# Will this change to a Trainium2 kernel pass its check?

The kernel runs 3 model parts in a row (fnetl, yuan, dsdec) on the 8 cores of one Trainium2 chip. It is written with Tile and Bass and kept as a source tree under src/, which a build step joins into one file. The check builds it, runs it in the instruction-level simulator with the race detector on, and compares the outputs with a reference. The source before the change passes.

## The change

~~~diff
--- a/src/dsdec/stage_enter.py
+++ b/src/dsdec/stage_enter.py
@@ -3,6 +3,7 @@
     nc, a, pe, act, dve = kit.nc, kit.arena, kit.pe, kit.act, kit.dve
     with kit.section("dsdec_enter") as s:
         half = KD // 2
+        kit.warm(s, 4, 3)
         for part in range(2):
             total = a.bank(part, 192)
             for r in range(8):
--- a/src/schedule.py
+++ b/src/schedule.py
@@ -54,10 +54,10 @@
 def dsdec(kit):
     nc, a, send = kit.nc, kit.arena, kit.exchange.send
     stage_cache.prepare_weights(kit)
+    stage_cache.turn_sequence(kit, 1)
     stage_enter.run(kit)
     stage_queries.run(kit)
     send(scatter(a["QS"][:], a["GQ"][:]))
-    stage_cache.turn_sequence(kit, 1)
     stage_cache.turn_sequence(kit, 2)
     stage_attend.run(kit)
     send(scatter(a["CS"][:], a["GC"][:]))
--- a/src/yuan/attend.py
+++ b/src/yuan/attend.py
@@ -103,16 +103,22 @@
     p.values_leave(1, full[1], dve, nc.vector)
     p.values_leave(2, full[2], dve, nc.vector)
     act.hold(nc.tensor, heads[0].raised[1])
-    turned = heads[0].turned_leave(heads[0].turn(), act, nc.scalar)
+    kit.warm(s, 5, 1)
+    full = heads[0].turn()
+    turned = heads[0].turned_leave(full, act, nc.scalar)
     heads[1].normalise()
+    kit.warm(s, 0, 0.6)
     act.hold(nc.tensor, turned)
     for line, count in p.values_out:
         line.hold(nc.tensor, count)
     mixed = heads[0].mix()
-    turned = heads[1].turned_leave(heads[1].turn(), dve, nc.vector)
+    full = heads[1].turn()
+    turned = heads[1].turned_leave(full, dve, nc.vector)
+    kit.warm(s, 0, 0.6)
     pe.hold(nc.scalar, mixed)
     act.tick(nc.scalar.copy(a["MIX"][:, 0, :], a.bank(MIXED[0], T)))
     dve.hold(nc.tensor, turned)
     pe.hold(nc.scalar, heads[1].mix())
+    kit.warm(s, 0, 0.4)
     return act.tick(nc.scalar.copy(a["MIX"][:, 1, :], a.bank(MIXED[1], T)))
 
--- a/src/yuan/stage_attention.py
+++ b/src/yuan/stage_attention.py
@@ -5,7 +5,7 @@
 def run(kit):
     nc, a, pe, act, dve = kit.nc, kit.arena, kit.pe, kit.act, kit.dve
     with kit.section("yuan_attention") as s:
-        kit.warm(s, 7, 5)
+        kit.warm(s, 7, 8)
         mixed = attend.run(kit, s)
         kit.stream.feed(until="WDN", after=(pe, 2))
         act.hold(nc.tensor, mixed)
--- a/src/yuan/stage_ffn.py
+++ b/src/yuan/stage_ffn.py
@@ -10,7 +10,7 @@
         parts = [a[f"IN{part}"][:].rearrange("p r (k t) -> p r k t", k=KD // 2) for part in range(2)]
         made = []
         pool.tick(zero_tail(nc.gpsimd, a["HID"]))
-        kit.warm(s, 7, 5)
+        kit.warm(s, 7, 7)
         def products(m, part):
             first, count = FT[m]
             for k in range(KD // 2):
~~~

## Review

The diff adds or enlarges calls of kit.warm and moves turn_sequence(kit, 1) before stage_enter. This search asks where warm and turn_sequence are defined and which calls of warm exist in src/.

~~~text
$ grep -rnE 'warm|turn_sequence' src
src/schedule.py:60:    stage_cache.turn_sequence(kit, 1)
src/schedule.py:61:    stage_cache.turn_sequence(kit, 2)
src/common/kit.py:20:    def warm(self, s, bank, microseconds):
src/fnetl/stage_ffn.py:82:        kit.warm(s, BIAS_BANK - 1, 5)
src/fnetl/stage_norm.py:15:        kit.warm(s, 3, 5)
src/dsdec/stage_cache.py:50:def turn_sequence(kit, b):
src/dsdec/stage_ffn.py:11:        kit.warm(s, 5, 4)
src/dsdec/stage_finish.py:7:        kit.warm(s, 4, 4)
src/yuan/stage_ffn.py:13:        kit.warm(s, 7, 5)
src/yuan/stage_attention.py:8:        kit.warm(s, 7, 5)
src/yuan/stage_norm.py:13:        kit.warm(s, 4, 5)
~~~

The search placed warm at src/common/kit.py line 20 and turn_sequence at src/dsdec/stage_cache.py line 50, and listed the existing warm calls. This read asks what warm writes, into which bank, and whether it waits or ticks.

~~~text
$ cat -n src/common/kit.py | sed -n '1,80p'
1	from src.common.arena import Arena
2	from src.common.exchange import Exchange
3	from src.common.lines import Line
4	from src.common.section import Section
5	from src.common.stream import Stream
6	class Kit:
7	    def __init__(self, tc, ins, outs):
8	        self.tc, self.nc, self.ins, self.outs = tc, tc.nc, ins, outs
9	        nc = tc.nc
10	        self.pe = Line(tc, nc.tensor, "pe")
11	        self.act = Line(tc, nc.scalar, "act")
12	        self.dve = Line(tc, nc.vector, "dve")
13	        self.pool = Line(tc, nc.gpsimd, "pool")
14	        self.lines = (self.pe, self.act, self.dve, self.pool)
15	        self.arena = Arena(nc)
16	        self.stream = Stream(tc)
17	        self.exchange = Exchange(tc)
18	    def section(self, name):
19	        return Section(self, name)
20	    def warm(self, s, bank, microseconds):
21	        nc, zero = self.nc, self.arena["ZERO"]
22	        for _ in range(round(microseconds / 0.11)):
23	            ins = nc.tensor.matmul(self.arena.bank(bank, 256), zero[:, :128], zero[:], start=True, stop=True)
24	        self.pe.tick(ins)
25	        s.ends(self.pe, zero)
~~~

The search placed turn_sequence at src/dsdec/stage_cache.py line 50, which the diff moves ahead of stage_enter. This read asks which tiles, banks, waits and ticks that function uses.

~~~text
$ cat -n src/dsdec/stage_cache.py | sed -n '1,80p'
1	from concourse import mybir
2	from src.common.constants import IDENT, TURN_D
3	from src.common.layout import cols
4	from src.common.stream import Load
5	from src.dsdec.config import KC, TILES
6	ALU, BF = mybir.AluOpType, mybir.dt.bfloat16
7	def turn_tiles(kit, banks, jobs):
8	    nc, a, pe = kit.nc, kit.arena, kit.pe
9	    left = []
10	    for n, (dst, tiles, rows) in enumerate(jobs):
11	        if n >= len(banks):
12	            line, count = left[n - len(banks)]
13	            line.hold(nc.tensor, count)
14	        width = 128 * len(tiles)
15	        out = a.bank(banks[n % len(banks)], width, rows=rows, dtype=BF)
16	        for j, tile in enumerate(tiles):
17	            ins = nc.tensor.transpose(out[:, 128 * j : 128 * j + 128], tile, a["CB"][:, :128])
18	        line, engine = (kit.dve, nc.vector) if n % 2 else (kit.act, nc.scalar)
19	        copy = nc.vector.tensor_copy if n % 2 else nc.scalar.copy
20	        pe.hold(engine, pe.tick(ins))
21	        left.append((line, line.tick(copy(dst, out))))
22	def prepare_weights(kit):
23	    nc, a, pe, act, dve = kit.nc, kit.arena, kit.pe, kit.act, kit.dve
24	    with kit.section("dsdec_prepare") as s:
25	        nc.vector.memset(a["M3S"][:], 0.0)
26	        nc.vector.memset(a["QP"][:], 0.0)
27	        dve.tick(nc.vector.memset(a["QS"][:], 0.0))
28	        s.ends(dve, a["QS"])
29	        turn = nc.vector.tensor_scalar_mul(a["M3"][:64, 64:128], a["CB"][:64, TURN_D : TURN_D + 64], a["TURN3"][:64, 1:2])
30	        dve.tick(turn)
31	        dve.chain()
32	        m3, cos = a["M3"][:64, 0:64], a["TURN3"][:64, 0:1]
33	        rotation = nc.vector.scalar_tensor_tensor(m3, a["CB"][:64, IDENT : IDENT + 64], cos, a["M3"][:64, 64:128], ALU.mult, ALU.add)
34	        dve.hold(nc.scalar, dve.tick(rotation))
35	        kit.stream.aside(nc.scalar, [Load("M3S", a["M3S"], a["M3S"][8:72, :], m3)])
36	        s.at(kit.stream.side, kit.stream.side_count, (a["M3"],))
37	        jobs = [(a["WUKT"][:, h, :], [a["WUK"][:, k, 128 * h : 128 * h + 128] for k in range(KC)], 128) for h in range(2)]
38	        turn_tiles(kit, (0, 1, 2, 3), jobs + sequence_jobs(kit, 0))
39	        s.last()
40	        s.ends(pe, *a.get("WUK", "LAT", "ROT", "CB"))
41	        s.ends(act, *a.get("WUKT", "LATT", "ROTT"))
42	        s.ends(dve, *a.get("WUKT", "LATT", "ROTT", "QP", "M3", "M3S", "TURN3"))
43	        s.ends_all(pe, act, dve)
44	def sequence_jobs(kit, b):
45	    a, jobs = kit.arena, []
46	    for k in range(KC):
47	        tiles = [a["LAT"][:, b, t, cols(k)] for t in range(TILES)]
48	        jobs.append((a["LATT"][:, k, b, :], tiles, 128))
49	    return jobs + [(a["ROTT"][:64, b, :], [a["ROT"][:, b, t, :] for t in range(TILES)], 64)]
50	def turn_sequence(kit, b):
51	    a, pe, act, dve = kit.arena, kit.pe, kit.act, kit.dve
52	    with kit.section(f"dsdec_turn{b}") as s:
53	        turn_tiles(kit, (0, 1, 2, 3), sequence_jobs(kit, b))
54	        s.last()
55	        s.ends(pe, *a.get("LAT", "ROT", "CB"))
56	        s.ends(act, *a.get("LATT", "ROTT"))
57	        s.ends(dve, *a.get("LATT", "ROTT"))
58	        s.ends_all(pe, act, dve)
~~~

warm writes 256 columns of the named bank from ZERO, ticks pe once, ends ZERO on pe, and holds nothing; turn_sequence uses banks 0 to 3, and the holds in turn_tiles are on ticks of its own jobs. This read asks how the section class handles ends, last and ends_all.

~~~text
$ cat -n src/common/section.py | sed -n '1,80p'
1	class Section:
2	    def __init__(self, kit, name):
3	        self.kit, self.done = kit, {}
4	        self.guard = kit.tc.tile_critical(name=name, done=self.done)
5	    def __enter__(self):
6	        for line in self.kit.lines:
7	            line.n = 0
8	        self.kit.arena.touched.clear()
9	        self.kit.arena.used.clear()
10	        self.kit.stream.enter(self)
11	        self.guard.__enter__()
12	        return self
13	    def ends(self, line, *tensors):
14	        self.at(line.sem, line.n, tensors)
15	    def ends_all(self, *lines):
16	        for line in lines:
17	            self.ends(line, *(self.kit.arena.banks[i] for i in sorted(self.kit.arena.touched)))
18	    def at(self, sem, value, tensors):
19	        self.done.setdefault((sem, value), []).extend(t[:] for t in tensors)
20	    def last(self):
21	        for line in self.kit.lines:
22	            if line.n:
23	                line.chain()
24	                line.tick(line.engine.nop())
25	                self.at(line.sem, line.n, ())
26	    def __exit__(self, *exc):
27	        listed = {t.name for tensors in self.done.values() for t in tensors}
28	        missing = {name for name in self.kit.arena.used if self.kit.arena.placed[name].name not in listed}
29	        assert exc[0] or not missing, f"done= leaves out {sorted(missing)}: the section would drain"
30	        for line in self.kit.lines:
31	            assert exc[0] or not line.n or (line.sem, line.n) in self.done, "last() is missing"
32	        return self.guard.__exit__(*exc)
~~~

The diff adds four warm calls to src/yuan/attend.py on banks 5 and 0. This read asks which banks the heads use there, and what waits precede their reads and overwrites.

~~~text
$ cat -n src/yuan/attend.py | sed -n '1,80p'
1	from concourse import mybir
2	from src.common.constants import CAUSAL
3	from src.yuan.config import T, TT
4	from src.yuan.project import Projection, keys, queries
5	ACTF, ALU, AX = mybir.ActivationFunctionType, mybir.AluOpType, mybir.AxisListType
6	SCORES = ((4, 5, 6), (7, 0, 1))
7	TURNED, MIXED = (5, 6), (2, 3)
8	STARTS = (0, 320, 520)
9	class Head:
10	    def __init__(self, kit, head):
11	        self.kit, self.head = kit, head
12	        stat = kit.arena["STAT"][:, 16 + 16 * head : 32 + 16 * head]
13	        self.low, self.total, self.rate = (stat[:, 3 * j : 3 * j + 3] for j in range(3))
14	        self.scored, self.found, self.raised, self.scaled = [], [], [], []
15	    def weights(self, i):
16	        first, rows = TT[i]
17	        return self.kit.arena["P"][:rows, self.head, i, : first + rows]
18	    def score(self):
19	        kit, nc, a = self.kit, self.kit.nc, self.kit.arena
20	        k, q, ident = keys(kit, self.head), queries(kit, self.head), a["CB"]
21	        for i, (first, rows) in enumerate(TT):
22	            s = a.bank(SCORES[self.head][i], first + rows, rows=rows)
23	            nc.tensor.matmul(s, q[:, first : first + rows], k[:, : first + rows], start=True, stop=False)
24	            causal = ident[:rows, CAUSAL : CAUSAL + rows]
25	            ins = nc.tensor.matmul(s[:, first : first + rows], ident[:rows, :rows], causal, start=False, stop=True)
26	            self.scored.append(kit.pe.tick(ins))
27	    def maxima(self):
28	        kit, nc = self.kit, self.kit.nc
29	        for i, (first, rows) in enumerate(TT):
30	            kit.pe.hold(nc.vector, self.scored[i])
31	            s = kit.arena.bank(SCORES[self.head][i], first + rows, rows=rows)
32	            self.found.append(kit.dve.tick(nc.vector.tensor_reduce(self.low[:rows, i : i + 1], s, AX.X, ALU.max, negate=True)))
33	    def exponentials(self):
34	        kit, nc = self.kit, self.kit.nc
35	        for i, (first, rows) in enumerate(TT):
36	            kit.dve.hold(nc.scalar, self.found[i])
37	            s = kit.arena.bank(SCORES[self.head][i], first + rows, rows=rows)
38	            ins = nc.scalar.activation(
39	                self.weights(i), s, ACTF.Exp, bias=self.low[:rows, i : i + 1], accum_out=self.total[:rows, i : i + 1]
40	            )
41	            self.raised.append(kit.act.tick(ins))
42	    def normalise(self):
43	        kit, nc = self.kit, self.kit.nc
44	        for i, (_, rows) in enumerate(TT):
45	            kit.act.hold(nc.vector, self.raised[i])
46	            kit.dve.tick(nc.vector.reciprocal(self.rate[:rows, i : i + 1], self.total[:rows, i : i + 1]))
47	        for i, (_, rows) in enumerate(TT):
48	            kit.dve.hold(nc.vector, kit.dve.n - 2 + i if i == 0 else kit.dve.n)
49	            w = self.weights(i)
50	            self.scaled.append(kit.dve.tick(nc.vector.tensor_scalar_mul(w, w, self.rate[:rows, i : i + 1])))
51	    def turn(self):
52	        kit, nc, a = self.kit, self.kit.nc, self.kit.arena
53	        flat = a.bank(TURNED[self.head], 600, dtype=mybir.dt.bfloat16)
54	        for i, (first, rows) in enumerate(TT):
55	            kit.dve.hold(nc.tensor, self.scaled[i])
56	            for j in range(i + 1):
57	                at, cols = STARTS[j] + first - TT[j][0], TT[j][1]
58	                block = a["P"][:rows, self.head, i, TT[j][0] : TT[j][0] + cols]
59	                ins = nc.tensor.transpose(flat[:cols, at : at + rows], block, a["CB"][:rows, :rows])
60	        return kit.pe.tick(ins)
61	    def turned_leave(self, full, line, engine):
62	        kit, a = self.kit, self.kit.arena
63	        copy = kit.nc.scalar.copy if line is kit.act else kit.nc.vector.tensor_copy
64	        flat = a.bank(TURNED[self.head], 600, dtype=mybir.dt.bfloat16)
65	        kit.pe.hold(engine, full)
66	        for j, (first, rows) in enumerate(TT):
67	            ins = copy(a["PTT"][:rows, self.head, j, : T - first], flat[:rows, STARTS[j] : STARTS[j] + T - first])
68	        return line.tick(ins)
69	    def mix(self):
70	        a, out = self.kit.arena, self.kit.arena.bank(MIXED[self.head], T)
71	        for j, (first, rows) in enumerate(TT):
72	            v = a["V"][:rows, j, 128 * self.head : 128 * self.head + 128]
73	            ins = self.kit.nc.tensor.matmul(out[:, first:], v, a["PTT"][:rows, self.head, j, : T - first], start=j == 0, stop=j == 2)
74	        return self.kit.pe.tick(ins)
75	def run(kit, s):
76	    nc, a, pe, act, dve = kit.nc, kit.arena, kit.pe, kit.act, kit.dve
77	    p, heads = Projection(kit), [Head(kit, 0), Head(kit, 1)]
78	    p.raw(0)
79	    p.raw(1)
80	    p.turn(0)
~~~

This read asks how run orders its waits around the lines where the diff inserts the warm calls.

~~~text
$ cat -n src/yuan/attend.py | sed -n '80,130p'
80	    p.turn(0)
81	    p.raw(2)
82	    p.turn(1)
83	    p.raw(3)
84	    s.ends(pe, *a.get("GZ", "WK", "WQ"))
85	    p.turn(2)
86	    act.hold(nc.tensor, p.turned[1])
87	    heads[0].score()
88	    heads[0].maxima()
89	    heads[0].exponentials()
90	    p.turn(3)
91	    act.hold(nc.tensor, p.turned[3])
92	    dve.hold(nc.tensor, p.products[3])
93	    heads[1].score()
94	    heads[1].maxima()
95	    kit.pool.hold(nc.tensor, p.by_block)
96	    full = [p.values(0), p.values(1)]
97	    act.hold(nc.tensor, heads[0].raised[0])
98	    full.append(p.values(2))
99	    s.ends(pe, *a.get("GZC", "WV"))
100	    heads[0].normalise()
101	    heads[1].exponentials()
102	    p.values_leave(0, full[0], act, nc.scalar)
103	    p.values_leave(1, full[1], dve, nc.vector)
104	    p.values_leave(2, full[2], dve, nc.vector)
105	    act.hold(nc.tensor, heads[0].raised[1])
106	    turned = heads[0].turned_leave(heads[0].turn(), act, nc.scalar)
107	    heads[1].normalise()
108	    act.hold(nc.tensor, turned)
109	    for line, count in p.values_out:
110	        line.hold(nc.tensor, count)
111	    mixed = heads[0].mix()
112	    turned = heads[1].turned_leave(heads[1].turn(), dve, nc.vector)
113	    pe.hold(nc.scalar, mixed)
114	    act.tick(nc.scalar.copy(a["MIX"][:, 0, :], a.bank(MIXED[0], T)))
115	    dve.hold(nc.tensor, turned)
116	    pe.hold(nc.scalar, heads[1].mix())
117	    return act.tick(nc.scalar.copy(a["MIX"][:, 1, :], a.bank(MIXED[1], T)))
~~~

The diff puts kit.warm(s, 4, 3) at the head of src/dsdec/stage_enter.py. This read asks which banks and waits that stage uses and whether its first instructions depend on a pe count.

~~~text
$ cat -n src/dsdec/stage_enter.py | sed -n '1,60p'
1	from src.dsdec.config import KD
2	def run(kit):
3	    nc, a, pe, act, dve = kit.nc, kit.arena, kit.pe, kit.act, kit.dve
4	    with kit.section("dsdec_enter") as s:
5	        half = KD // 2
6	        for part in range(2):
7	            total = a.bank(part, 192)
8	            for r in range(8):
9	                ins = nc.tensor.matmul(total, a["CB"][:, :128], a[f"GX{part}"][:, r, :], start=r == 0, stop=r == 7)
10	            line, engine = (act, nc.scalar) if part else (dve, nc.vector)
11	            copy = nc.scalar.copy if part else nc.vector.tensor_copy
12	            pe.hold(engine, pe.tick(ins))
13	            s.ends(pe, a[f"GX{part}"])
14	            x = a["X3T"][:, half * part : half * part + half, :]
15	            line.tick(copy(x, total.rearrange("p (m t) -> p m t", m=half)))
16	            s.ends(line, a["X3T"])
17	        kit.stream.feed(20, after=(pe, pe.n))
18	        s.last()
19	        s.ends(pe, a["CB"])
20	        s.ends_all(pe, act, dve)
~~~

In src/yuan/attend.py head 1 scores bank 0 (line 6), read by maxima and exponentials; line 108 holds act only after the new bank 0 warm. This read asks which banks values and turn use in project.py and which waits they carry.

~~~text
$ cat -n src/yuan/project.py | sed -n '1,80p'
1	from concourse import mybir
2	from src.common.constants import TURN_Y
3	from src.yuan.config import KZ, SCALE, T, TT
4	MULT = mybir.AluOpType.mult
5	ORDER = (("WK", 0), ("WQ", 0), ("WK", 1), ("WQ", 1))
6	RAW, TURNED, VALUES = (0, 1), (2, 3), (2, 3, 4)
7	class Projection:
8	    def __init__(self, kit):
9	        self.kit, a = kit, kit.arena
10	        self.z = a["GZ"][:].rearrange("p r (k t) -> p r k t", k=KZ)
11	        self.products, self.turns, self.turned, self.values_out = [], [], [], []
12	        by_block = a["GZC"][:].rearrange("p k (r t) -> p k r t", r=8)
13	        self.by_block = kit.pool.tick(kit.nc.gpsimd.tensor_copy(by_block, self.z.rearrange("p r k t -> p k r t")))
14	    def raw(self, j):
15	        kit, (name, head) = self.kit, ORDER[j]
16	        nc, a, pe, dve = kit.nc, kit.arena, kit.pe, kit.dve
17	        if j >= 2:
18	            dve.hold(nc.tensor, self.products[j - 2])
19	        out = a.bank(RAW[j % 2], T)
20	        for k in range(KZ):
21	            w = a[name][:, k, 128 * head : 128 * head + 128]
22	            ins = nc.tensor.matmul(out, w, self.z[:, :, k, :], start=k == 0, stop=k == KZ - 1)
23	        pe.hold(nc.vector, pe.tick(ins))
24	        if j >= 2:
25	            pe.hold(nc.vector, self.turns[j - 2])
26	        ab = a["AB"][:, j % 2]
27	        nc.vector.tensor_tensor(ab[:, 0, :], out, a["COS2"][:], MULT)
28	        self.products.append(dve.tick(nc.vector.tensor_tensor(ab[:, 1, :], out, a["SIN2"][:], MULT)))
29	    def turn(self, j):
30	        kit = self.kit
31	        nc, a, pe, act, dve = kit.nc, kit.arena, kit.pe, kit.act, kit.dve
32	        if j >= 2:
33	            act.hold(nc.tensor, self.turned[j - 2])
34	        dve.hold(nc.tensor, self.products[j])
35	        out, ab = a.bank(TURNED[j % 2], T), a["AB"][:, j % 2]
36	        nc.tensor.matmul(out, a["CB"][:, :128], ab[:, 0, :], start=True, stop=False)
37	        ins = nc.tensor.matmul(out, a["CB"][:, TURN_Y : TURN_Y + 128], ab[:, 1, :], start=False, stop=True)
38	        self.turns.append(pe.tick(ins))
39	        pe.hold(nc.scalar, self.turns[j])
40	        scale = SCALE if ORDER[j][0] == "WQ" else 1.0
41	        self.turned.append(act.tick(nc.scalar.mul(a["QK"][:, j, :], out, scale)))
42	    def values(self, i):
43	        kit, (first, count) = self.kit, TT[i]
44	        out = kit.arena.bank(VALUES[i], 256, rows=count)
45	        for k in range(KZ):
46	            z = kit.arena["GZC"][:, k, first : first + count]
47	            ins = kit.nc.tensor.matmul(out, z, kit.arena["WV"][:, k, :], start=k == 0, stop=k == KZ - 1)
48	        return kit.pe.tick(ins)
49	    def values_leave(self, i, full, line, engine):
50	        kit, count = self.kit, TT[i][1]
51	        copy = kit.nc.scalar.copy if line is kit.act else kit.nc.vector.tensor_copy
52	        kit.pe.hold(engine, full)
53	        self.values_out.append((line, line.tick(copy(kit.arena["V"][:count, i, :], kit.arena.bank(VALUES[i], 256, rows=count)))))
54	def keys(kit, head):
55	    return kit.arena["QK"][:, ORDER.index(("WK", head)), :]
56	def queries(kit, head):
57	    return kit.arena["QK"][:, ORDER.index(("WQ", head)), :]
~~~

project.py puts values in banks 2, 3 and 4, and tensor's holds on values_out (attend.py 109-110) come after the warm. The moved turn_sequence(kit, 1) reads LAT and ROT and writes LATT and ROTT, as src/dsdec/stage_cache.py shows. This search asks where those tiles are placed and who else touches them.

~~~text
$ grep -rnE '"(LAT|ROT|LATT|ROTT)"|LAT ROT' src
src/common/plan.py:98:    "LATT": ("B", 0, (128, 4, 3, 1024), bf),
src/common/plan.py:99:    "ROTT": ("B", 24576, (128, 3, 1024), bf),
src/common/plan.py:102:    "LAT": ("F", 0, (128, 3, 8, 512), bf),
src/common/plan.py:103:    "ROT": ("F", 24576, (128, 3, 8, 64), bf),
src/dsdec/stage_cache.py:40:        s.ends(pe, *a.get("WUK", "LAT", "ROT", "CB"))
src/dsdec/stage_cache.py:41:        s.ends(act, *a.get("WUKT", "LATT", "ROTT"))
src/dsdec/stage_cache.py:42:        s.ends(dve, *a.get("WUKT", "LATT", "ROTT", "QP", "M3", "M3S", "TURN3"))
src/dsdec/stage_cache.py:47:        tiles = [a["LAT"][:, b, t, cols(k)] for t in range(TILES)]
src/dsdec/stage_cache.py:48:        jobs.append((a["LATT"][:, k, b, :], tiles, 128))
src/dsdec/stage_cache.py:49:    return jobs + [(a["ROTT"][:64, b, :], [a["ROT"][:, b, t, :] for t in range(TILES)], 64)]
src/dsdec/stage_cache.py:55:        s.ends(pe, *a.get("LAT", "ROT", "CB"))
src/dsdec/stage_cache.py:56:        s.ends(act, *a.get("LATT", "ROTT"))
src/dsdec/stage_cache.py:57:        s.ends(dve, *a.get("LATT", "ROTT"))
src/dsdec/stage_attend.py:13:            q, keys = (a["QP"][:, k, b, :], a["LATT"][:, k, b, cols]) if k < KC else (a["QP"][:64, k, b, :], a["ROTT"][:64, b, cols])
src/dsdec/stage_attend.py:72:                p, lat = prt[:, t, 32 * b : 32 * b + 32], a["LAT"][:, b, t, :]
src/dsdec/stage_attend.py:105:        s.ends(pe, *a.get("QP", "LATT", "ROTT", "GQ", "CB", "LNB", "M3S", "LNT", "PR", "PD", "PRT", "LAT", "CTX"))
src/dsdec/loads.py:8:        out += [Load("LAT", a["LAT"], a["LAT"][:, b, t : t + 4], whole[:, t : t + 4]) for t in (0, 4)]
src/dsdec/loads.py:10:    return out + [Load("ROT", a["ROT"], a["ROT"][:], rot)]
~~~

This search asks in which stages each stream.feed and stream.aside stands, and with what bounds.

~~~text
$ grep -rnE 'stream\.(feed|aside|plan|side)' src
src/schedule.py:23:    kit.stream.plan(fnetl_loads.plan(kit), yuan_loads.plan(kit), dsdec_loads.plan(kit))
src/common/constants.py:42:    kit.stream.aside(engine, loads + extra)
src/fnetl/stage_rows.py:14:        kit.stream.feed(until="WK")
src/fnetl/stage_ffn.py:83:        kit.stream.feed(until="WV", after=(pe, 2))
src/fnetl/stage_ffn.py:84:        kit.stream.feed(24)
src/fnetl/stage_norm.py:17:        kit.stream.feed(16, after=(pe, full[1]))
src/dsdec/stage_enter.py:17:        kit.stream.feed(20, after=(pe, pe.n))
src/dsdec/stage_cache.py:35:        kit.stream.aside(nc.scalar, [Load("M3S", a["M3S"], a["M3S"][8:72, :], m3)])
src/dsdec/stage_cache.py:36:        s.at(kit.stream.side, kit.stream.side_count, (a["M3"],))
src/dsdec/stage_attend.py:86:        kit.stream.feed(until="WD3", after=(pe, counts[0]))
src/yuan/stage_ffn.py:26:                kit.stream.feed(until="WO3", after=(pe, pe.tick(ins)))
src/yuan/stage_ffn.py:42:        kit.stream.feed(32, after=(pe, full))
src/yuan/stage_attention.py:10:        kit.stream.feed(until="WDN", after=(pe, 2))
~~~

The search for LAT listed src/dsdec/loads.py lines 8 and 10 as the loads of LAT and ROT. This read asks in which order the loads of dsdec stand, and where LAT for sequence 1 comes among them.

~~~text
$ cat -n src/dsdec/loads.py | sed -n '1,60p'
1	from src.common import layout
2	from src.common.stream import Load
3	from src.dsdec.config import HID, KC, MINE, TILES
4	def cache(kit):
5	    a, ins, out = kit.arena, kit.ins, []
6	    for b in range(MINE):
7	        whole = ins["dsdec_lat_past"][b].rearrange("(p t) c -> p t c", t=TILES)
8	        out += [Load("LAT", a["LAT"], a["LAT"][:, b, t : t + 4], whole[:, t : t + 4]) for t in (0, 4)]
9	    rot = ins["dsdec_rot_past"][:, :, :].rearrange("b (p t) c -> p b t c", t=TILES)
10	    return out + [Load("ROT", a["ROT"], a["ROT"][:], rot)]
11	def angles(kit):
12	    t, out = kit.arena["TURN3"], []
13	    for c, name in enumerate(("dsdec_cos", "dsdec_sin")):
14	        out += [Load("TURN3", t, t[32 * h : 32 * h + 32, c : c + 1], kit.ins[name][:, :].rearrange("o e -> e o")) for h in range(2)]
15	    return out
16	def latent(kit, place, name):
17	    return Load(place, kit.arena[place], kit.arena[place][:], kit.ins[name][:, :, :].rearrange("(k p) h e -> p k (h e)", k=KC))
18	def plan(kit):
19	    a, ins, out = kit.arena, kit.ins, angles(kit) + cache(kit)
20	    out += [latent(kit, "WUK", "dsdec_w_uk"), latent(kit, "WUV", "dsdec_w_uv")]
21	    out += layout.load(kit, "WQ3", "dsdec_w_q") + layout.load(kit, "WKV", "dsdec_w_kv")
22	    out.append(Load("GCR", a["GCR"], a["GCR"][:, :], ins["dsdec_g_c"][:].unsqueeze(0).to_broadcast([3, 512])))
23	    src = ins["dsdec_w_o"]
24	    out += [Load("WO3", a["WO3"], a["WO3"][:, h, :], src[128 * h : 128 * h + 128, :]) for h in range(2)]
25	    gate, up = layout.load(kit, "WG3", "dsdec_w_gate", 4), layout.load(kit, "WU3", "dsdec_w_up", 4)
26	    for pair in zip(gate, up):
27	        out += pair
28	    wd, src = a["WDN"], ins["dsdec_w_down"]
29	    out += [Load("WD3", wd, wd[:, k, :], src[128 * k : 128 * k + 128, :]) for k in range(5)]
30	    return out + [Load("WD3", wd, wd[: HID - 640, 5, :], src[640:HID, :])]
~~~

The feed search showed src/yuan/stage_ffn.py feeding until WO3, after the LAT loads. The first bank 0 warm in src/yuan/attend.py seems to have no wait on head 1's exponentials. This read asks for TT, hence the columns of bank 0.

~~~text
$ cat -n src/yuan/config.py | sed -n '1,40p'
1	T, D, F, HEADS, E = 320, 2048, 5504, 16, 128
2	ROWS = T // 8
3	KD = D // 128
4	KZ = KD // 2
5	MY_HEADS = HEADS // 8
6	HID = F // 8
7	FT = [(128 * m, min(128, HID - 128 * m)) for m in range(6)]
8	TT = [(0, 120), (120, 120), (240, 80)]
9	LATE = 16
10	SCALE = 0.088388348
11	ALL = ("core_a", "core_b", "hbm")
12	SPEC = {
13	    "yuan_w_q": (None, ALL),
14	    "yuan_w_k": (None, ALL),
15	    "yuan_w_v": (None, ALL),
16	    "yuan_w_o": (ALL, None),
17	    "yuan_w_gate": (None, ALL),
18	    "yuan_w_up": (None, ALL),
19	    "yuan_w_down": (ALL, None),
20	}
~~~

TT gives blocks 120, 120, 80. Remaining question for the check: does the unguarded bank 0 warm in src/yuan/attend.py get reported?

## Verdict

1. The change adds or lengthens warm matmuls, which hold nothing (kit.py 20-25), and moves turn_sequence(kit, 1) ahead of stage_enter.
2. Move: LAT and ROT precede WO3 in dsdec/loads.py and are fed by yuan/stage_ffn.py 26; banks 0 to 3 are listed by ends_all (stage_cache.py 58). Closed.
3. Bank 4 in dsdec_enter is listed by stage_enter.py 20. Closed.
4. Counts: stage_attention.py 10 uses pe 2, reached before the new ticks; stage_enter.py 17 uses pe.n as it stands there, which counts the new warm's tick too. Longer bank 7 warms keep their place. Closed.
5. Bank 5 warm: attend.py 105 holds raised[1] of head 0, and line 36 makes that exponential follow its maximum. Closed.
6. First bank 0 warm: SCORES (line 6) puts head 1, block 1 there; the scalar engine's exponential (lines 37-41, called at 101) reads columns 0 to 239, inside the warm's 256. Before, line 108 held turned, a later act tick, ahead of mix. The warm now stands before that hold. Tensor's holds between head 1's scores (line 93) and the warm are by_block, head 0's raised[0] and raised[1], and head 0's scaled, which the vector engine makes without waiting for head 1's exponentials. VALUES (2, 3, 4) adds no bank 0 wait.
7. That overwrite has no order after the read, so a data race is likely reported. Later bank 0 warms follow line 108.

Forecast: data race.

## The check

~~~text
tile_stack_fnetl_yuan_dsdec.py: 41 modules, 1753 lines
E   concourse.bass_interp.WorkerRaceCondition: Worker process crashed during simulation: 1 (exit code 1), 2 (exit code 1), 3 (exit code 1), 4 (exit code 1), 5 (exit code 1), 6 (exit code 1), 7 (exit code 1), 8 (exit code 1)
E   Worker 1 raised bass_rust.PsumBankConflict: PSUM bank conflict (core 0): PE WRITE(bank0) and the earlier Activation READ(bank0) both use PSUM bank 0, partitions 0-31, and nothing orders them: the earlier instruction is Activation instruction #83 and engine PE is only synchronized with Activation instructions through #81. Two engines may not access one 2048-byte PSUM bank within the same 32-partition quadrant at the same time, reads included and whether or not their bytes overlap (here partitions 0-119 on Activation and 0-127 on PE): the bank is one single-ported RAM per partition and the hardware does not arbitrate. On trn2 the NEFF runs to completion and NRT reports TRAINIUM_NC_ERROR_TYPE_PSUM_COLLISION (NRT_EXEC_COMPLETED_WITH_ERR, code 1004), a colliding read can return corrupted data and a colliding Activation or DVE write is mostly dropped; measured for every pairing of a PE write, an Activation read or write and a DVE read or write in one block, clean across quadrants and across banks. Order the two with a semaphore wait, or put them on different banks. (neuron-cc's schedul
E   Prior Instruction I-1501 : ACT Activation wait:S[line_pe]>=36 out=[dt.bfloat16@timed_kernel/P_1434_set+1280:[[1920, 120], [1, 240]], dt.float32@timed_kernel/STAT_503_set+36:[[64, 120], [1, 1]]] in=[dt.float32@bank0_set:[[512, 120], [1, 240]], dt.float32@timed_kernel/STAT_503_set+33:[[64, 120], [1, 1]], 1, 0] func=ActivationFunctionType.Exp  update:S[line_act]++1 layer=timed_kernel
E   Current Instruction I-1547 :  PE Matmult out=[dt.float32@bank0_set:[[512, 128], [1, 256]]] in=[dt.bfloat16@timed_kernel/ZERO_175_set:[[256, 128], [1, 256]], dt.bfloat16@timed_kernel/ZERO_175_set:[[256, 128], [1, 128]]] start_tensor_calc=True stop_tensor_calc=True tile_size=(128, 128) tile_position=(0, 0)  layer=timed_kernel
E   Prior READ AP: PhysicalAccessPattern(ap=[[512, 120], [1, 240]], offset=0, dtype=dt.float32, dynamic_ap_info=None, memref='bank0', memsetref='bank0_set', shape_register=None, bass_ap=None)
E   Current WRITE AP: PhysicalAccessPattern(ap=[[512, 128], [1, 256]], offset=0, dtype=dt.float32, dynamic_ap_info=None, memref='bank0', memsetref='bank0_set', shape_register=None, bass_ap=None)
E   Prior Instruction Traceback:
E     File "test_sim_stack_fnetl_yuan_dsdec.py", line 1161, in test_tile_stack_fnetl_yuan_dsdec
E       _rtest()
E     File "test_sim_stack_fnetl_yuan_dsdec.py", line 867, in test_tile_stack_fnetl_yuan_dsdec
E       _ret = tile_stack_fnetl_yuan_dsdec_kernel(tc, ins, outs)
E     File "src/main.py:5, in tile_stack_fnetl_yuan_dsdec_kernel
E       schedule__run(tc, ins, outs)
E     File "src/schedule.py:25, in schedule__run
E       schedule__yuan(kit)
E     File "src/schedule.py:45, in schedule__yuan
E       yuan_stage_attention__run(kit)
E     File "src/yuan/stage_attention.py:9, in yuan_stage_attention__run
E       mixed = yuan_attend__run(kit, s)
E     File "src/yuan/attend.py:101, in yuan_attend__run
E       heads[1].exponentials()
E     File "src/yuan/attend.py:38, in exponentials
E       ins = nc.scalar.activation(
E   Current Instruction Traceback:
E     File "test_sim_stack_fnetl_yuan_dsdec.py", line 1161, in test_tile_stack_fnetl_yuan_dsdec
E       _rtest()
E     File "test_sim_stack_fnetl_yuan_dsdec.py", line 867, in test_tile_stack_fnetl_yuan_dsdec
E       _ret = tile_stack_fnetl_yuan_dsdec_kernel(tc, ins, outs)
E     File "src/main.py:5, in tile_stack_fnetl_yuan_dsdec_kernel
E       schedule__run(tc, ins, outs)
E     File "src/schedule.py:25, in schedule__run
E       schedule__yuan(kit)
E     File "src/schedule.py:45, in schedule__yuan
E       yuan_stage_attention__run(kit)
E     File "src/yuan/stage_attention.py:9, in yuan_stage_attention__run
E       mixed = yuan_attend__run(kit, s)
E     File "src/yuan/attend.py:110, in yuan_attend__run
E       kit.warm(s, 0, 0.6)
E     File "src/common/kit.py:23, in warm
E       ins = nc.tensor.matmul(self.arena.bank(bank, 256), zero[:, :128], zero[:], start=True, stop=True)
E   (The other workers' errors are in this exception's `raised`, and on stderr.)
1 failed
~~~

## Finding the cause

The check answered the question: it reports the bank 0 warm at src/yuan/attend.py 110 against head 1's exponential. Question for this run: does that warm pass on bank 6, head 0's third score bank, which was read before turned[3]?

The message is PsumBankConflict on bank 0: the PE write at attend.py 110 (kit.warm(s, 0, 0.6), added by the change) against the earlier Activation read #83, the exponential of head 1, block 1, called at line 101. PE knows Activation only through #81. SCORES places that block in bank 0, and the hold on turned, a later act tick, comes after the warm. Bank 6 can take this warm: head 0's third exponential read it before the scalar engine made turned[3], which tensor holds ahead of heads[1].score(), and that exponential itself waited for the vector engine's maximum. The next writer of bank 6 is heads[1].turn(), on the same engine and after the warm. The two later bank 0 warms follow the hold on turned.

~~~diff
--- a/src/yuan/attend.py
+++ b/src/yuan/attend.py
@@ -107,7 +107,7 @@
     full = heads[0].turn()
     turned = heads[0].turned_leave(full, act, nc.scalar)
     heads[1].normalise()
-    kit.warm(s, 0, 0.6)
+    kit.warm(s, 6, 0.6)
     act.hold(nc.tensor, turned)
     for line, count in p.values_out:
         line.hold(nc.tensor, count)
~~~

The check should pass: the first warm after head 0's turn writes bank 6, whose readers are ordered through turned[3]; the two bank 0 warms come after the hold on turned, and the moved turn_sequence and bank 4 warm are ordered between sections.

~~~text
tile_stack_fnetl_yuan_dsdec.py: 41 modules, 1753 lines
Relative error of output 0 in the simulator: 2.731e-03
Relative error of output 1 in the simulator: 6.265e-03
Relative error of output 2 in the simulator: 7.225e-03
1 passed
~~~

## Why

In src/yuan/attend.py the change put kit.warm(s, 0, 0.6) ahead of act.hold(nc.tensor, turned). SCORES gives bank 0 to head 1's second score block, which the scalar engine's exponential reads. warm has no hold of its own, and by the message the tensor engine was synchronized with Activation only through #81, while that read is #83. The check raised PsumBankConflict between the two. Moving just this warm to bank 6, with the rest of the change kept, passed; that isolates this warm's use of bank 0 as the cause. Before this warm, bank 6 was last read by head 0's third exponential, ahead of turned[3], for which the tensor engine already waits. In these runs, the warm failed on a bank whose scalar read no earlier tensor wait covered, and held on one whose last scalar read such a wait covered.

Read before the verdict: src/common/kit.py:1-80, src/dsdec/stage_cache.py:1-80, src/common/section.py:1-80, src/yuan/attend.py:1-80, src/yuan/attend.py:80-130, src/dsdec/stage_enter.py:1-60, src/yuan/project.py:1-80, src/dsdec/loads.py:1-60, src/yuan/config.py:1-40.
